# Will this change to a Trainium2 kernel pass its check?

The kernel runs 3 model parts in a row (opt350, modernb, gemma1b) on the 8 cores of one Trainium2 chip. It is written with Tile and Bass and kept as a source tree under src/, which a build step joins into one file. The check builds it, runs it in the instruction-level simulator with the race detector on, and compares the outputs with a reference. The source before the change passes.

## The change

~~~diff
--- a/src/gemma1b/cache.py
+++ b/src/gemma1b/cache.py
@@ -25,9 +25,9 @@
     t.keys_turned += ends
 def clear_new(cx, t):
     pool = cx.pool
-    for tile in (t.parts, t.xg, t.part4, t.high, t.low, t.sum8):
+    t.cleared = pool.do(pool.eng.memset(t.sum8[:], 0.0))
+    for tile in (t.xg, t.part4, t.high, t.low, t.parts):
         pool.do(pool.eng.memset(tile[:], 0.0))
-    t.cleared = pool.last()
     pool.do(pool.eng.memset(t.tail[:, 1:128], OUT))
     pool.do(pool.eng.memset(t.tail[:, 0:1], 0.0))
 def clear_values(cx, t, ready):
@@ -37,8 +37,9 @@
         pool.do(pool.eng.memset(t.v[:, s, BLK, :], 0.0))
 def gains(cx, t):
     dve = cx.dve
-    dve.see(t.gain_in, t.cleared)
+    dve.see(t.gain_in)
     dve.tick(dve.eng.tensor_scalar_add(t.gain4[:], t.gain4[:], 1.0))
+    dve.see(t.cleared)
     with cx.nc.allow_low_precision(reason="a single one and zeros"):
         dve.tick(dve.eng.tensor_reduce(t.sum8[:, 0:16], cx.ident[:].rearrange("p (r c) -> p c r", c=16), X, ALU.add))
     dve.tick(dve.eng.tensor_reduce(t.sum4[:], cx.ident32[:].rearrange("p (b q) -> p q b", q=32), X, ALU.add))
--- a/src/gemma1b/layer.py
+++ b/src/gemma1b/layer.py
@@ -38,7 +38,6 @@
 def mlp_weights(cx, g, m):
     plan.mlp_load(cx, g, EARLY, [m.up_free], cx.sp.pid == 0)
     plan.mlp_load(cx, g, (("wgate", 0, 9), ("wup", 0, 9)), [m.up_free], cx.sp.pid != 0)
-    plan.mlp_load(cx, g, (("wdown", 0, 8),), [m.picked], cx.sp.pid != 0)
 def small(cx, g):
     cache.clear_new(cx, g)
     g.weighted = factor_weights(cx, g)
@@ -61,7 +60,7 @@
         value = new_value(cx, g, v, [])
         mix = att.weigh(cx, g, r, duo, shifted, [value, *g.values])
         load_table(cx, Gelu)
-        plan.mlp_load(cx, g, BEHIND_X2, [project(cx, g, g.w, [mix])], cx.sp.pid == 0)
+        plan.mlp_load(cx, g, BEHIND_X2, [project(cx, g, g.w, [mix])])
 def feed(cx, g):
     with section(cx, "gemma1b_mlp"):
         down(cx, g, g.w, [hidden(cx, g, g.w)])
~~~

## Review

The diff alters clear_new, gains and two mlp_load calls. This look reads src/gemma1b/cache.py from its top, where the first hunks lie. The question is which lines wait on t.cleared, and in what order the pool engine clears t.tail and t.parts.

~~~text
$ cat -n src/gemma1b/cache.py | sed -n '1,75p'
1	from concourse import mybir
2	from src.common.consts import OUT, ROW, columns
3	from src.common.rings import as_bf16
4	from src.gemma1b.config import BLK, OWN
5	ALU = mybir.AluOpType
6	X = mybir.AxisListType.X
7	TURNS = [(s, f, b) for s in range(OWN) for f in (0, 1) for b in range(BLK)]
8	def turn_keys(cx, t, *lanes):
9	    pe, ring = cx.pe, cx.ring
10	    out = t.kT[:].rearrange("p s f b c -> p (s f b c)")
11	    r, duo = ring.take(pe)
12	    ends = []
13	    for half, lane in enumerate(lanes):
14	        lo = t.turned_keys
15	        blocks = TURNS[lo:lo + 8]
16	        t.turned_keys += len(blocks)
17	        bank = as_bf16(duo)[:, half * 1024:half * 1024 + 128 * len(blocks)]
18	        for i, (s, f, b) in enumerate(blocks):
19	            pe.see(t.staged[s])
20	            last = pe.eng.transpose(bank[:, i * 128:(i + 1) * 128], t.kst[s][:, b, f * 128:(f + 1) * 128], cx.ident[:])
21	        lane.see(pe.tick(last))
22	        cut = out[:, lo * 128:(lo + len(blocks)) * 128]
23	        ends.append(lane.tick(lane.eng.copy(cut, bank) if lane is cx.act else lane.eng.tensor_copy(cut, bank)))
24	    ring.give(r, *ends)
25	    t.keys_turned += ends
26	def clear_new(cx, t):
27	    pool = cx.pool
28	    for tile in (t.parts, t.xg, t.part4, t.high, t.low, t.sum8):
29	        pool.do(pool.eng.memset(tile[:], 0.0))
30	    t.cleared = pool.last()
31	    pool.do(pool.eng.memset(t.tail[:, 1:128], OUT))
32	    pool.do(pool.eng.memset(t.tail[:, 0:1], 0.0))
33	def clear_values(cx, t, ready):
34	    pool = cx.pool
35	    pool.see(*ready)
36	    for s in range(OWN):
37	        pool.do(pool.eng.memset(t.v[:, s, BLK, :], 0.0))
38	def gains(cx, t):
39	    dve = cx.dve
40	    dve.see(t.gain_in, t.cleared)
41	    dve.tick(dve.eng.tensor_scalar_add(t.gain4[:], t.gain4[:], 1.0))
42	    with cx.nc.allow_low_precision(reason="a single one and zeros"):
43	        dve.tick(dve.eng.tensor_reduce(t.sum8[:, 0:16], cx.ident[:].rearrange("p (r c) -> p c r", c=16), X, ALU.add))
44	    dve.tick(dve.eng.tensor_reduce(t.sum4[:], cx.ident32[:].rearrange("p (b q) -> p q b", q=32), X, ALU.add))
45	    at = ROW["gemma1b_g_a"][0]
46	    dve.tick(dve.eng.tensor_scalar_add(t.gain[:].rearrange("p n j -> p (n j)"), cx.vcols[:, at:at + 36], 1.0))
47	    for h in range(5):
48	        dve.tick(dve.eng.tensor_copy(t.gqk[:, h, :], columns(cx, "gemma1b_g_qn" if h < 4 else "gemma1b_g_kn")))
~~~

Lines 28 to 32 show that t.parts was the first tile cleared and t.sum8 the last before t.cleared; t.tail comes later, and line 40 is a wait on t.cleared; t.parts has no reader there. This look opens src/gemma1b/layer.py, named by the diff. The question is where clear_new, gains and mlp_weights run, and who touches t.parts, t.xg and the wdown pieces.

~~~text
$ cat -n src/gemma1b/layer.py | sed -n '1,75p'
1	from concourse import mybir
2	from src.common.section import section
3	from src.common.ahead import load_table
4	from src.gemma1b import attention as att
5	from src.gemma1b import cache, plan
6	from src.gemma1b.finish import finish, residual
7	from src.gemma1b.heads import heads, new_value
8	from src.gemma1b.heads import project as project_tokens
9	from src.gemma1b.heads import weights as factor_weights
10	from src.gemma1b.mlp import down, hidden
11	from src.gemma1b.project import project
12	from src.modernb import plan as modernb_plan
13	Exp = mybir.ActivationFunctionType.Exp
14	Gelu = mybir.ActivationFunctionType.Gelu_apprx_tanh
15	def keys(cx, g, s, after):
16	    g.staged[s] = cx.stream.load(*plan.cache(cx, "k", s, g.kst[s][:]), after=after)
17	def values(cx, g, s, after=()):
18	    g.values.append(cx.stream.load(*plan.cache(cx, "v", s, g.v[:, s, 0:17, :]), after=after))
19	def turn_waiting(cx, g):
20	    cache.turn_keys(cx, g, cx.act, cx.dve)
21	def turn_norming(cx, g):
22	    for lanes in ((cx.act, cx.act), (cx.act, cx.act), (cx.act, cx.act), (cx.act,)):
23	        cache.turn_keys(cx, g, *lanes)
24	def key_weights(cx, g, m, t, sent):
25	    modernb_plan.load(cx, m, 3, [sent])
26	    g.w.update(cx.stream.run(plan.projections(cx, g, ("wk", "wv")), after=[t.up_free], cond=cx.sp.pid == 0))
27	def clear(cx, g, t):
28	    cache.clear_values(cx, g, [t.wo_free])
29	def first_values(cx, g):
30	    with section(cx, "gemma1b_values"):
31	        values(cx, g, 0, g.keys_turned)
32	def attention_weights(cx, g, m, t, sent):
33	    modernb_plan.load(cx, m, 4, [sent])
34	    g.w.update(cx.stream.run(plan.projections(cx, g, ("wq",)), after=[t.down_free], cond=cx.sp.pid == 0))
35	    values(cx, g, 1)
36	    g.w["wo"] = cx.stream.load(*plan.rows(cx, "w_o", g.wo[:]), after=[m.kv_used])
37	EARLY, BEFORE_X2, BEHIND_X2 = (("wgate", 0, 6),), (("wgate", 6, 9), ("wup", 0, 9)), (("wdown", 0, 8),)
38	def mlp_weights(cx, g, m):
39	    plan.mlp_load(cx, g, EARLY, [m.up_free], cx.sp.pid == 0)
40	    plan.mlp_load(cx, g, (("wgate", 0, 9), ("wup", 0, 9)), [m.up_free], cx.sp.pid != 0)
41	    plan.mlp_load(cx, g, (("wdown", 0, 8),), [m.picked], cx.sp.pid != 0)
42	def small(cx, g):
43	    cache.clear_new(cx, g)
44	    g.weighted = factor_weights(cx, g)
45	    cache.gains(cx, g)
46	def tokens(cx, g, m):
47	    with section(cx, "gemma1b_tokens"):
48	        projected = project_tokens(cx, g, g.w, m.y1T, [m.picked])
49	        marks = heads(cx, g, m.y1T, projected)
50	        plan.mlp_load(cx, g, BEFORE_X2, [marks[0]], cx.sp.pid == 0)
51	def attention(cx, g):
52	    with section(cx, "gemma1b_attention"):
53	        load_table(cx, Exp)
54	        q = g.got[:, 0:16].rearrange("p (f h c) -> p f h c", f=2, h=4)
55	        k, v = (g.got[:, at:at + 4].rearrange("p (f c) -> p f c", f=2) for at in (16, 20))
56	        x = g.got[:, 24:36].rearrange("p (j c) -> p j c", j=6)
57	        cx.dve.tick(cx.dve.eng.tensor_copy(g.x[:, 0:6, :], x))
58	        cx.dve.tick(cx.dve.eng.tensor_copy(g.x[:, 6:9, :], x[:, 0:3, :]))
59	        r, duo, full = att.scores(cx, g, q, k, g.keys_turned)
60	        shifted = att.peak(cx, g, duo, full)
61	        value = new_value(cx, g, v, [])
62	        mix = att.weigh(cx, g, r, duo, shifted, [value, *g.values])
63	        load_table(cx, Gelu)
64	        plan.mlp_load(cx, g, BEHIND_X2, [project(cx, g, g.w, [mix])], cx.sp.pid == 0)
65	def feed(cx, g):
66	    with section(cx, "gemma1b_mlp"):
67	        down(cx, g, g.w, [hidden(cx, g, g.w)])
68	def last(cx, g):
69	    with section(cx, "gemma1b_residual"):
70	        rest = residual(cx, g)
71	    with section(cx, "gemma1b_finish"):
72	        finish(cx, g, rest)
~~~

Lines 42 to 45 put factor_weights between clear_new and gains; lines 38 to 41 and 64 give the wdown loads with their conditions; users of t.parts and t.xg are not shown there. Hazards: cleared tiles read before a wait, and wdown landing on live memory or in a stuck queue. This look opens src/gemma1b/plan.py from the import on line 5. The question is what mlp_load does without a condition.

~~~text
$ cat -n src/gemma1b/plan.py | sed -n '1,80p'
1	from types import SimpleNamespace
2	from src.common.arena import F32
3	from src.gemma1b.config import BLK, D, E, HID, HID4, KT, OUT4, OWN, TOK
4	SMALL = 4608
5	def place(cx):
6	    m = cx.mem
7	    t = SimpleNamespace(w={}, turned_keys=0, keys_turned=[], staged={}, values=[])
8	    t.kT = m.place("g_kT", "east", 0, [128, OWN, 2, BLK, 128])
9	    t.kst = [m.place(f"g_kst{s}", "eastmid", 17408 + 8704 * s, [128, BLK, E]) for s in range(OWN)]
10	    t.v = m.place("g_v", "eastmid", 26112, [128, OWN, BLK + 1, E])
11	    t.wgate = m.place("g_wgate", "down", 0, [128, KT, HID])
12	    t.wup = m.place("g_wup", "down", 15552, [128, KT, HID])
13	    view = lambda lo, n: cx.up[:, lo:lo + KT * n].rearrange("p (j c) -> p j c", j=KT)
14	    t.wk, t.wv, t.wq = view(0, E), view(KT * E, E), view(2 * KT * E, 1024)
15	    t.wo = m.place("g_wo", "west", 0, [128, 8, D])
16	    t.wdown = m.place("g_wdown", "west", 27648, [108, 8, D])
17	    t.gain4 = m.place("g_gain4", "const", 2432, [128, OUT4])
18	    at = SMALL
19	    def small(name, shape, dtype=F32):
20	        nonlocal at
21	        size = (4 if dtype is F32 else 2)
22	        for n in shape[1:]:
23	            size *= n
24	        out = m.place(f"g_{name}", "act", at, shape, dtype)
25	        at += -(-size // 32) * 32
26	        return out
27	    bf = cx.ones.dtype
28	    t.pack = small("pack", [128, 8, 36], bf)
29	    t.got = small("got", [128, 36], bf)
30	    t.xq = small("xq", [128, KT, TOK], bf)
31	    t.xsq = small("xsq", [128, KT, TOK])
32	    t.xsum = small("xsum", [128, TOK])
33	    t.xsum6 = small("xsum6", [128, 6, TOK])
34	    t.part6 = small("part6", [128, 6, TOK])
35	    t.parts6 = small("parts6", [96, 3])
36	    t.ms6 = small("ms6", [96, 1])
37	    t.rstd6 = small("rstd6", [96, 1])
38	    t.diag6 = small("diag6", [96, 96])
39	    t.sq6 = small("sq6", [128, 6, 2, TOK])
40	    t.gain = small("gain", [128, 4, KT])
41	    t.gqk = small("gqk", [128, 5, 2])
42	    t.tail = small("tail", [1, 128], bf)
43	    t.x = small("x", [128, KT, OWN])
44	    t.xg1 = small("xg1", [128, KT, OWN])
45	    t.sq = small("sq", [128, KT, OWN])
46	    t.part2 = small("part2", [128, OWN], bf)
47	    t.ms2 = small("ms2", [128, OWN])
48	    t.rstd2 = small("rstd2", [128, OWN])
49	    t.vraw = small("vraw", [128, 2, TOK])
50	    t.qk = small("qk", [128, 5, 2, TOK])
51	    t.turn = small("turn", [128, 5, 2, TOK])
52	    t.turned = small("turned", [128, 5, 2, TOK])
53	    t.peak = small("peak", [128, 8])
54	    t.top = small("top", [8, 1])
55	    t.tops = small("tops", [8, OWN, BLK + 1, 4])
56	    t.pT = small("pT", [128, OWN, BLK + 1, 4], bf)
57	    t.sums = small("sums", [128, 8])
58	    t.rsum = small("rsum", [128, 8])
59	    t.mixT = small("mixT", [128, 8, OWN], bf)
60	    t.y = small("y", [128, KT, OWN])
61	    t.x2 = small("x2", [128, KT, OWN])
62	    t.x2all = small("x2all", [128, 8, KT, OWN])
63	    t.sq2 = small("sq2", [128, 8, KT, OWN])
64	    t.xg = small("xg", [128, KT, 32], bf)
65	    t.part4 = small("part4", [128, 32])
66	    t.high = small("high", [128, KT, 32], bf)
67	    t.low = small("low", [128, KT, 32], bf)
68	    t.ms4 = small("ms4", [128, 1])
69	    t.rstd4 = small("rstd4", [128, 1])
70	    t.sumsq = small("sumsq", [128, 1])
71	    t.gelu = small("gelu", [128, HID4], bf)
72	    t.hid = small("hid", [128, HID4], bf)
73	    t.hidT = small("hidT", [108, 2, 128], bf)
74	    t.part_out = small("part_out", [128, OUT4], bf)
75	    t.parts = small("parts", [128, D], bf)
76	    t.sum8 = small("sum8", [128, 32], bf)
77	    t.sum4 = small("sum4", [128, 32])
78	    t.squares = small("squares", [128, OUT4], bf)
79	    t.yg = small("yg", [128, OUT4])
80	    t.y2 = small("y2", [128, OUT4], bf)
~~~

That read stopped at line 80, so mlp_load stays unseen; it showed g_wdown in region west at 27648, g_wo there at 0, and xg, high, low, parts and sum8 placed in this order in region act, with other tiles between some of them. This look continues plan.py from the mlp_load calls in the diff. The question is how a missing condition is passed on and what rows mlp_load reads on each worker.

~~~text
$ cat -n src/gemma1b/plan.py | sed -n '81,140p'
81	    assert at <= 26176, at
82	    m.expose(t.pack, t.got, t.x2, t.x2all, t.part_out, t.parts, t.y2)
83	    return t
84	def cache(cx, name, s, tile):
85	    return (tile, cx.ins[f"gemma1b_{name}_past"][s, 0, :, :].rearrange("(p b) e -> p b e", b=BLK))
86	def rows(cx, name, tile):
87	    return (tile, cx.ins[f"gemma1b_{name}"][:, :].rearrange("(j p) n -> p j n", p=128))
88	def projections(cx, t, names):
89	    return {n: rows(cx, f"w_{n[1:]}", getattr(t, n)[:]) for n in names}
90	def load_gain(cx, t):
91	    for q in range(4):
92	        src = cx.ins["gemma1b_g_m2"][q * OUT4:(q + 1) * OUT4].unsqueeze(0).to_broadcast([32, OUT4])
93	        cx.sp.eng.dma_start(out=t.gain4[32 * q:32 * q + 32, :], in_=src).then_inc(cx.gain_sem, 16)
94	    t.gain_in = (cx.gain_sem, 64)
95	def mlp_load(cx, t, parts, after, cond=None):
96	    for name, lo, hi in parts:
97	        tile = getattr(t, name)
98	        src = cx.ins[f"gemma1b_w_{name[1:]}"][:, :].rearrange("(a p) n -> p a n", p=tile.shape[0])
99	        t.w[name] = t.w.get(name, []) + cx.stream.load(tile[:, lo:hi, :], src[:, lo:hi, :], after, cond)
100	        after = ()
~~~

Lines 95 to 100 show mlp_load passing tile, rows, after and cond to cx.stream.load and appending its result to t.w[name]; a missing condition becomes None, with the same rows for each worker. This grep follows those names, plus the tiles of clear_new. The question is who touches parts, xg, part4, high, low, sum8, where stream.load and the pool's last and do are defined, and what else lies in west.

~~~text
$ grep -rnE '\b[gt]\.(parts|xg|part4|high|low|sum8|cleared|wdown|tail)\b|def (load|run|do|last|see|tick|section)\b|"west"|weighted|"wdown"|mlp_weights|gemma1b\w*\.small\(|\.small\b' src
src/opt350/plan.py:16:    t.wdown = cx.up[:, 8 * K:16 * K].rearrange("p (j c) -> p j c", j=HT)
src/opt350/plan.py:69:    return {f"wdown{c}": (t.wdown[:, c * 4:(c + 1) * 4, :], w[:, c * 4:(c + 1) * 4, :])}
src/opt350/attention.py:9:    t.low, t.augmented, t.weights, t.peaks = {}, {}, {}, {}
src/opt350/ffn.py:43:            last = pe.eng.matmul(acc[0:OWN, cut], lhsT=t.hidT[:, m, 0:OWN], rhs=t.wdown[:, m, cut], start=False, stop=False)
src/opt350/ffn.py:55:                last = pe.eng.matmul(out, lhsT=t.wdown[:, m, c * 128:(c + 1) * 128], rhs=t.hidT[:, m, OWN:4 * OWN],
src/opt350/scores.py:41:    t.low[i] = dve.tick(dve.eng.tensor_tensor(t.shift[:, i, 1::64], neg, t.shift[:, i, 0::64], ALU.subtract))
src/opt350/scores.py:44:    pe.see(t.low[i], *side.credit)
src/gemma1b/layer.py:37:EARLY, BEFORE_X2, BEHIND_X2 = (("wgate", 0, 6),), (("wgate", 6, 9), ("wup", 0, 9)), (("wdown", 0, 8),)
src/gemma1b/layer.py:38:def mlp_weights(cx, g, m):
src/gemma1b/layer.py:41:    plan.mlp_load(cx, g, (("wdown", 0, 8),), [m.picked], cx.sp.pid != 0)
src/gemma1b/layer.py:44:    g.weighted = factor_weights(cx, g)
src/gemma1b/layer.py:68:def last(cx, g):
src/gemma1b/mlp.py:13:    return dve.tick(dve.eng.tensor_tensor(tokens(t.xg), t.x2all[:], gain, ALU.mult))
src/gemma1b/mlp.py:26:                       t.part4[:, 0:TOK].rearrange("p (r c) -> p r c", r=8), [])
src/gemma1b/mlp.py:34:                last = pe.eng.matmul(duo[rows, b * 512:b * 512 + HID4], lhsT=t.xg[:, j, :],
src/gemma1b/mlp.py:37:                rstd = factor(cx, t, side[:, 0:1], t.part4[:], cx.ones32[:, 0:1], mark)
src/gemma1b/mlp.py:55:    pe.see(w["wdown"], *ready)
src/gemma1b/mlp.py:60:                                 rhs=t.wdown[:, a, q * OUT4:(q + 1) * OUT4], start=a == 0, stop=a == 7)
src/gemma1b/plan.py:15:    t.wo = m.place("g_wo", "west", 0, [128, 8, D])
src/gemma1b/plan.py:16:    t.wdown = m.place("g_wdown", "west", 27648, [108, 8, D])
src/gemma1b/plan.py:42:    t.tail = small("tail", [1, 128], bf)
src/gemma1b/plan.py:64:    t.xg = small("xg", [128, KT, 32], bf)
src/gemma1b/plan.py:65:    t.part4 = small("part4", [128, 32])
src/gemma1b/plan.py:66:    t.high = small("high", [128, KT, 32], bf)
src/gemma1b/plan.py:67:    t.low = small("low", [128, KT, 32], bf)
src/gemma1b/plan.py:75:    t.parts = small("parts", [128, D], bf)
src/gemma1b/plan.py:76:    t.sum8 = small("sum8", [128, 32], bf)
src/gemma1b/plan.py:82:    m.expose(t.pack, t.got, t.x2, t.x2all, t.part_out, t.parts, t.y2)
src/gemma1b/finish.py:8:    high = dve.do(dve.eng.tensor_copy(tokens(t.high), t.x2all[:]))
src/gemma1b/finish.py:9:    low = dve.tick(dve.eng.tensor_tensor(tokens(t.low), t.x2all[:], tokens(t.high), ALU.subtract))
src/gemma1b/finish.py:14:        pieces = [(part, *piece) for part in (t.high, t.low) for piece in pieces if piece[1] < piece[2]]
src/gemma1b/finish.py:30:            last = pe.eng.matmul(duo[rows, b * 512:b * 512 + OUT4], lhsT=t.sum8[:], rhs=t.parts[:, q * OUT4:(q + 1) * OUT4],
src/gemma1b/attention.py:16:                pe.eng.matmul(duo[:, at:at + 4], lhsT=t.tail[:], rhs=cx.ones[0:1, 0:4], start=s == 0, stop=False)
src/gemma1b/cache.py:28:    for tile in (t.parts, t.xg, t.part4, t.high, t.low, t.sum8):
src/gemma1b/cache.py:30:    t.cleared = pool.last()
src/gemma1b/cache.py:31:    pool.do(pool.eng.memset(t.tail[:, 1:128], OUT))
src/gemma1b/cache.py:32:    pool.do(pool.eng.memset(t.tail[:, 0:1], 0.0))
src/gemma1b/cache.py:40:    dve.see(t.gain_in, t.cleared)
src/gemma1b/cache.py:43:        dve.tick(dve.eng.tensor_reduce(t.sum8[:, 0:16], cx.ident[:].rearrange("p (r c) -> p c r", c=16), X, ALU.add))
src/gemma1b/heads.py:54:    dve.see(sums, t.weighted)
(63 lines in all)
~~~

The grep showed dve writing t.xg (mlp.py line 13), t.high and t.low (finish.py lines 8 and 9), and pe reading t.tail (attention.py line 16); it cut off before common, so do, last and load stay unseen. The clears moved behind t.cleared leave these dve writes open. This grep follows pool. The question is which later waits in common name pool progress, and where do and load are defined.

~~~text
$ grep -rnE 'pool\b|def (load|run|do|last|see|tick|section)\b|\.kv_used|\.picked =|m\.picked\b|"west"' src/common
src/common/norm.py:13:    dve, pool = cx.dve, cx.pool
src/common/norm.py:19:    pool.see(dve.tick(dve.eng.tensor_scalar_add(st.var, st.var, eps)))
src/common/norm.py:20:    rstd = pool.do(pool.eng.tensor_tensor(st.rstd, st.var, cx.mhalf[0:st.rows, 0:1], ALU.pow))
src/common/norm.py:21:    return rstd, pool.tick(pool.eng.tensor_scalar(st.off, st.mean, st.rstd, -1.0, op0=ALU.mult, op1=ALU.mult))
src/common/section.py:19:def section(cx, name, closer=None, by_lanes=(), apart=()):
src/common/section.py:20:    nc, closer = cx.nc, closer or cx.pool
src/common/arena.py:14:    "west": (BASE + 120 * K, 51 * K),
src/common/colnorm.py:19:    pe, dve, pool = cx.pe, cx.dve, cx.pool
src/common/colnorm.py:21:    pool.see(dve.tick(dve.eng.tensor_scalar(t.ms[0:n, :], cell, 1.0 / count, eps, op0=ALU.mult, op1=ALU.add)))
src/common/colnorm.py:22:    dve.see(pool.tick(pool.eng.tensor_tensor(t.rstd[0:n, :], t.ms[0:n, :], cx.mhalf[0:n, 0:1], ALU.pow)))
src/common/core.py:12:        self.pool = Lane(tc, nc.gpsimd, "pool")
src/common/core.py:14:        self.lanes = (self.pe, self.act, self.dve, self.pool, self.sp)
src/common/stream.py:15:    def load(self, dst, src, after=(), cond=None):
src/common/stream.py:38:    def run(self, loads, after=(), cond=None):
src/common/lanes.py:7:    def tick(self, inst):
src/common/lanes.py:11:    def last(self):
src/common/lanes.py:13:    def see(self, *marks):
src/common/lanes.py:22:    def do(self, inst):
src/common/consts.py:18:    pool = cx.pool
src/common/consts.py:19:    pool.do(pool.eng.memset(t[:], 0.0))
src/common/consts.py:20:    return pool.tick(pool.eng.affine_select(
src/common/consts.py:24:    pool = cx.pool
src/common/consts.py:26:    cx.marks["ones"] = pool.tick(pool.eng.memset(cx.ones[:], 1.0))
src/common/consts.py:27:    pool.tick(pool.eng.memset(cx.mhalf[:], -0.5))
src/common/consts.py:30:    pool = cx.pool
src/common/consts.py:32:    cx.marks["ones32"] = pool.tick(pool.eng.memset(cx.ones32[:], 1.0))
~~~

The list showed Lane methods in src/common/lanes.py, stream.load and run in src/common/stream.py, a section closer defaulting to pool, and a dve wait on a pool tick in colnorm.py line 22. This look opens lanes.py, named for do, last and see. The question is what pool.do returns, and whether a later pool mark covers the earlier memsets.

~~~text
$ cat -n src/common/lanes.py | sed -n '1,40p'
1	class Lane:
2	    def __init__(self, tc, engine, name):
3	        self.eng = engine
4	        self.sem = tc.alloc_semaphore(name)
5	        self.n = 0
6	        self.seen = {}
7	    def tick(self, inst):
8	        inst.then_inc(self.sem, 1)
9	        self.n += 1
10	        return (self.sem, self.n)
11	    def last(self):
12	        return (self.sem, self.n)
13	    def see(self, *marks):
14	        for mark in marks:
15	            if isinstance(mark, list):
16	                self.see(*mark)
17	                continue
18	            sem, count = mark
19	            if count > self.seen.get(sem.num, 0):
20	                self.eng.wait_ge(sem, count)
21	                self.seen[sem.num] = count
22	    def do(self, inst):
23	        mark = self.tick(inst)
24	        self.see(mark)
25	        return mark
~~~

Among the hazards named are late clears against dve and remote writers of xg, high, low, part4 and parts, and a blocked queue from the wdown load. This look opens src/common/section.py, whose line 20 makes pool the default closer. The question is what a section's end waits on, and whether its lanes are ordered with pool's earlier work.

~~~text
$ cat -n src/common/section.py | sed -n '1,60p'
1	from contextlib import contextmanager
2	def names_in(instructions):
3	    aps = [getattr(a, "bass_ap", None) for i in instructions for a in (*i.ins, *i.outs)]
4	    return {ap.tensor.name for ap in aps if ap is not None}
5	class Open:
6	    def __init__(self, cx, closer):
7	        self.cx, self.closer, self.done, self.count = cx, closer, {}, 0
8	    def close(self, tensors):
9	        self.closer.eng.wait_ge(*self.closer.last()).then_inc(self.cx.fin, 1)
10	        self.count += 1
11	        return self.set(self.count, tensors)
12	    def set(self, count, tensors):
13	        self.done[(self.cx.fin, count)] = [t[:] for t in tensors]
14	        return count
15	    def free(self, marks, *tensors):
16	        self.closer.see(*marks)
17	        self.close(tensors)
18	@contextmanager
19	def section(cx, name, closer=None, by_lanes=(), apart=()):
20	    nc, closer = cx.nc, closer or cx.pool
21	    cx.in_order()
22	    before = {i.name for i in nc.all_instructions()}
23	    state = Open(cx, closer)
24	    with cx.tc.tile_critical(name=name, done=state.done):
25	        entered = state.close([])
26	        yield state
27	        for lane in cx.lanes:
28	            if lane is not closer and lane.n and lane not in apart:
29	                closer.see(lane.last())
30	        seen = names_in(i for i in nc.all_instructions() if i.name not in before)
31	        early = {ap.tensor.name for aps in state.done.values() for ap in aps}
32	        late = [t for t in cx.mem.tensors() if t.name in seen - early]
33	        private = {t.name for t in late if cx.mem.private(t)} | {t.name for t in by_lanes}
34	        state.set(entered, [t for t in late if t.name in private])
35	        state.close([t for t in late if t.name not in private])
36	    cx.in_order()
~~~

lanes.py lines 22 to 25 make pool.do tick, wait for its own mark and return it, so a later pool mark covers every pool.do memset issued before. section.py lines 25 to 35 mark private tensors done at entry and the others after closer waits. This look opens src/common/stream.py for load, listed above. The question is how a load with cond counts and picks a queue.

~~~text
$ cat -n src/common/stream.py | sed -n '1,60p'
1	RING = 16
2	FULL = (14 << 18, 14 << 16)
3	START = (6 << 18, 1 << 19)
4	RUN = 8192
5	def cuts(n, parts):
6	    at = [n * i // parts for i in range(parts + 1)]
7	    return list(zip(at, at[1:]))
8	class Stream:
9	    def __init__(self, tc, lane):
10	        self.lane = lane
11	        self.ring = [tc.alloc_semaphore(f"stream{i}") for i in range(RING)]
12	        self.count = 0
13	        self.flying = []
14	        self.limit, self.size = START
15	    def load(self, dst, src, after=(), cond=None):
16	        self.lane.see(*after)
17	        if len(dst.shape) == 2:
18	            return [self.piece(dst, src, 2 * dst.shape[0] * dst.shape[1], cond)]
19	        rows, tiles, width = dst.shape
20	        marks = []
21	        for left, right in cuts(width, -(-2 * width // RUN)):
22	            size = 2 * rows * tiles * (right - left)
23	            for lo, hi in cuts(tiles, min(-(-size // self.size), tiles)):
24	                piece = (dst[:, lo:hi, left:right], src[:, lo:hi, left:right])
25	                marks.append(self.piece(*piece, size * (hi - lo) // tiles, cond))
26	        return marks
27	    def piece(self, dst, src, size, cond=None):
28	        turn, slot = divmod(self.count, RING)
29	        sem = self.ring[slot]
30	        while self.flying and (len(self.flying) >= RING or sum(n for _, n in self.flying) + size > self.limit):
31	            mark, _ = self.flying.pop(0)
32	            self.lane.see(mark)
33	        self.lane.eng.dma_start(out=dst, in_=src, cond=cond, max_dma_last_dim=RUN).then_inc(sem, 16)
34	        self.count += 1
35	        mark = (sem, 16 * (turn + 1))
36	        self.flying.append((mark, size))
37	        return mark
38	    def run(self, loads, after=(), cond=None):
39	        return {name: self.load(dst, src, after, cond) for name, (dst, src) in loads.items()}
~~~

stream.py lines 27 to 37 use one lane and a ring of 16 semaphores, and cond leaves the counting alone; removing the wdown load also removes the sp lane's wait on m.picked, so a later load with no wait may have leaned on it. This grep follows those names. The question is where picked is set, and who uses west.

~~~text
$ grep -rnE '\.picked|mlp_weights|load_gain\(|gemma1b\.[a-z_]+|layer\.small|\.small\(cx|"west"|g_layer|attention_weights|first_values|factor\(|colnorm' src
src/main.py:2:from src.gemma1b.config import SHARDS as GEMMA
src/gemma1b/layer.py:6:from src.gemma1b.finish import finish, residual
src/gemma1b/layer.py:7:from src.gemma1b.heads import heads, new_value
src/gemma1b/layer.py:8:from src.gemma1b.heads import project as project_tokens
src/gemma1b/layer.py:9:from src.gemma1b.heads import weights as factor_weights
src/gemma1b/layer.py:10:from src.gemma1b.mlp import down, hidden
src/gemma1b/layer.py:11:from src.gemma1b.project import project
src/gemma1b/layer.py:29:def first_values(cx, g):
src/gemma1b/layer.py:32:def attention_weights(cx, g, m, t, sent):
src/gemma1b/layer.py:38:def mlp_weights(cx, g, m):
src/gemma1b/layer.py:41:    plan.mlp_load(cx, g, (("wdown", 0, 8),), [m.picked], cx.sp.pid != 0)
src/gemma1b/layer.py:48:        projected = project_tokens(cx, g, g.w, m.y1T, [m.picked])
src/gemma1b/mlp.py:3:from src.gemma1b.config import D, EPS, HID, KT, OUT4, OWN, HID4, TOK
src/gemma1b/mlp.py:4:from src.gemma1b.rms import sum_squares
src/gemma1b/mlp.py:14:def factor(cx, t, cell, left, right, *ready):
src/gemma1b/mlp.py:37:                rstd = factor(cx, t, side[:, 0:1], t.part4[:], cx.ones32[:, 0:1], mark)
src/gemma1b/project.py:3:from src.gemma1b.config import D, KT, OWN
src/gemma1b/project.py:4:from src.gemma1b.rms import by_gain, inverse_rms, sum_squares
src/gemma1b/rms.py:2:from src.common.colnorm import spread_power
src/gemma1b/rms.py:3:from src.gemma1b.config import EPS
src/gemma1b/plan.py:3:from src.gemma1b.config import BLK, D, E, HID, HID4, KT, OUT4, OWN, TOK
src/gemma1b/plan.py:15:    t.wo = m.place("g_wo", "west", 0, [128, 8, D])
src/gemma1b/plan.py:16:    t.wdown = m.place("g_wdown", "west", 27648, [108, 8, D])
src/gemma1b/plan.py:90:def load_gain(cx, t):
src/gemma1b/finish.py:2:from src.gemma1b.config import KT, OUT4
src/gemma1b/finish.py:3:from src.gemma1b.mlp import QUARTERS, factor, tokens
src/gemma1b/finish.py:37:    dve.see(factor(cx, t, x2[:, 512:513], t.sum4[:], t.sumsq[:], squared), scaled, done)
src/gemma1b/attention.py:2:from src.gemma1b.config import BLK, OWN, SCALE
src/gemma1b/cache.py:4:from src.gemma1b.config import BLK, OWN
src/gemma1b/heads.py:4:from src.gemma1b.config import BLK, D, E, EPS, KT, OWN, TOK
src/modernb/layer.py:70:        m.picked = mlp.down(cx, m, m.w, acc, hid)
src/modernb/mlp.py:41:    cx.act.see(t.picked)
src/modernb/project.py:1:from src.common.colnorm import norm_tiles
src/modernb/plan.py:7:    t.wk = m.place("m_wk", "west", 0, [128, KT, D])
src/modernb/plan.py:8:    t.wv = m.place("m_wv", "west", 9216, [128, KT, D])
src/modernb/plan.py:9:    t.wq = m.place("m_wq", "west", 18432, [128, KT, D])
src/modernb/plan.py:10:    t.wo = m.place("m_wo", "west", 27648, [128, KT, D])
src/modernb/plan.py:11:    t.wdown = m.place("m_wdown", "west", 36864, [128, HT, D])
src/schedule.py:34:            gemma_plan.load_gain(cx, g)
src/schedule.py:58:        gemma.first_values(cx, g)
(43 lines in all)
~~~

g_wdown at 27648 in west lies over m_wo (27648) and m_wdown (36864) of modernb; modernb/layer.py line 70 sets m.picked from mlp.down, and layer.py line 48 passes it to project_tokens. The list points to src/schedule.py. The question is which sp loads follow mlp_weights, and where small stands relative to exchanges.

~~~text
$ cat -n src/schedule.py | sed -n '1,80p'
1	from src.common import exchange
2	from src.common.arena import BF, F32
3	from src.common.consts import build_consts32, place_consts
4	from src.common.core import Core
5	from src.common.rings import Side
6	from src.common.section import section
7	from src.gemma1b import layer as gemma
8	from src.gemma1b import plan as gemma_plan
9	from src.modernb import layer as modernb
10	from src.modernb import plan as modernb_plan
11	from src.opt350 import layer as opt
12	from src.opt350 import plan as opt_plan
13	def gathered(cx, name, rows, width):
14	    tile = cx.nc.dram_tensor(name, [8 * rows, width], BF)
15	    return tile, [[tile[r * rows:(r + 1) * rows, :]] for r in range(1, 8)]
16	def store(cx, out, own, tile, rows):
17	    cx.nc.sync.dma_start(out=out[0:rows, :], in_=own[:])
18	    cx.nc.sync.dma_start(out=out[rows:8 * rows, :], in_=tile[rows:8 * rows, :], cond=cx.sp.pid == 0)
19	def run(tc, ins, outs):
20	    nc = tc.nc
21	    cx = Core(tc, ins, outs)
22	    cx.side = Side(cx.duos[3])
23	    cx.stat = cx.mem.place("stat", "const", 7168, [128, 64], F32)
24	    place_consts(cx)
25	    t, m, g = opt_plan.place(cx), modernb_plan.place(cx), gemma_plan.place(cx)
26	    y0_in, y0_slots = gathered(cx, "y0_in", 96, 1024)
27	    y1_in, y1_slots = gathered(cx, "y1_in", 48, 768)
28	    acc = cx.duos[3]
29	    flat = lambda x: x[:, :, :].rearrange("p a c -> p (a c)")
30	    with exchange.alltoall(cx, t.heads[:], t.mixT[:], "R p (S c) -> S p R c"):
31	        with section(cx, "opt350_heads"):
32	            opt.begin(cx, t)
33	            modernb.begin(cx, m)
34	            gemma_plan.load_gain(cx, g)
35	            build_consts32(cx)
36	            opt.heads(cx, t)
37	    tokens = [[flat(t.x1P[:, d, 4 * h:4 * h + 4, :]) for d in range(3)] for h in (0, 1)]
38	    with exchange.four(cx, tokens[0] + tokens[1]) as peers:
39	        modernb.constants(cx, m, lambda: opt.open_project(cx, t), lambda: opt.spread_gains(cx, t), lambda sent: (
40	            t.w.update(cx.stream.run(opt_plan.down_loads(cx, t, 1), [sent])), modernb.weights(cx, m, 1, [])))
41	        opt.project(cx, t)
42	        for h in (0, 1):
43	            peers.send(tokens[h], [flat(t.x1T[:, 4 * h:4 * h + 4, :])] * 3, h == 1)
44	    with exchange.four(cx, [flat(x) for half in t.part_in for x in half]) as peers:
45	        opt.up_own(cx, t, lambda sent: (gemma.keys(cx, g, 0, [sent, t.east_free]), gemma.keys(cx, g, 1, [t.wo_free]),
46	                                        modernb.weights(cx, m, 2, [])))
47	        opt.peers(cx, t, lambda: gemma.clear(cx, g, t))
48	        peers.send([flat(x) for x in t.part_in[0]], [flat(x) for x in t.part_out[0]], False)
49	        opt.peers_rest(cx, t)
50	        peers.send([flat(x) for x in t.part_in[1]], [flat(x) for x in t.part_out[1]], True)
51	        modernb.slots(cx, m)
52	    pieces = lambda x: [flat(x[:, 6 * h:6 * h + 6, :]) for h in (0, 1)]
53	    links = {-2: ([flat(m.kv[0])], [flat(m.last)]), -1: (pieces(m.kv[1]), pieces(m.mine)),
54	             1: (pieces(m.kv[2]), pieces(m.mine)), 2: ([flat(m.kv[3])], [flat(m.first)])}
55	    with exchange.neighbours(cx, links):
56	        opt.down_own(cx, t, lambda sent: gemma.key_weights(cx, g, m, t, sent), lambda: gemma.turn_waiting(cx, g),
57	                     lambda: gemma.turn_norming(cx, g))
58	        gemma.first_values(cx, g)
59	        modernb.keys(cx, m, t.y0, t.y0_marks, lambda: opt.rest(cx, t))
60	    modernb.queries(cx, m, lambda sent: gemma.attention_weights(cx, g, m, t, sent))
61	    with exchange.to_zero(cx, y0_slots, [t.y0[:]], long=True):
62	        modernb.windows(cx, m, acc)
63	    modernb.attention(cx, m, acc)
64	    with exchange.from_zero(cx, g.got[:], [g.pack[:, r, :] for r in range(8)]):
65	        modernb.feed(cx, m, acc, lambda: gemma.small(cx, g), lambda: gemma.mlp_weights(cx, g, m))
66	        gemma.tokens(cx, g, m)
67	    with exchange.to_zero(cx, y1_slots, [m.y1[:]], long=True):
68	        modernb.out(cx, m, acc)
69	    x2 = g.x2[:].rearrange("p j c -> p (j c)")
70	    with exchange.gather(cx, g.x2all[:].rearrange("p r j c -> p r (j c)"), x2, "R p c -> S p R c"):
71	        gemma.attention(cx, g)
72	    store(cx, outs[0], t.y0, y0_in, 96)
73	    store(cx, outs[1], m.y1, y1_in, 48)
74	    quarter = [slice(288 * q, 288 * q + 288) for q in range(4)]
75	    with exchange.to_zero(cx, [[g.parts[16 * r:16 * r + 16, cut] for cut in quarter] for r in range(1, 8)],
76	                          [g.part_out[32 * q:32 * q + 16, :] for q in range(4)], last=True):
77	        gemma.feed(cx, g)
78	    gemma.last(cx, g)
79	    for q, cut in enumerate(quarter):
80	        (nc.sync, nc.scalar)[q % 2].dma_start(out=outs[2][:, cut], in_=g.y2[32 * q:32 * q + 16, :])
~~~

schedule.py lines 64 to 77 put small and mlp_weights into modernb.feed, then tokens, then attention inside the x2all gather, then feed inside the send of parts; load_gain stands earlier, at line 34. Heads.py line 54 is a dve wait on t.weighted, and this look opens that file. The question is whether weighted is a pool mark, and where m.picked is awaited.

~~~text
$ cat -n src/gemma1b/heads.py | sed -n '1,80p'
1	from concourse import mybir
2	from src.common.consts import column
3	from src.common.matmul import standing
4	from src.gemma1b.config import BLK, D, E, EPS, KT, OWN, TOK
5	ALU = mybir.AluOpType
6	X = mybir.AxisListType.X
7	Square = mybir.ActivationFunctionType.Square
8	N = 6 * TOK
9	def weights(cx, t):
10	    pool = cx.pool
11	    for i, (v, qk) in enumerate(((0.0, 1.0 / E), (1.0 / D, EPS / D), (EPS, EPS * EPS))):
12	        pool.do(pool.eng.memset(t.parts6[0:N, i:i + 1], qk))
13	        pool.do(pool.eng.memset(t.parts6[0:TOK, i:i + 1], v))
14	    return pool.last()
15	def project(cx, t, w, y1T, ready):
16	    pe, dve, ring = cx.pe, cx.dve, cx.ring
17	    dve.see(*ready)
18	    gain = lambda lo, hi: t.gain[:, 0, lo:hi].unsqueeze(2).to_broadcast([128, hi - lo, TOK])
19	    dve.tick(dve.eng.tensor_tensor(t.xq[:, 0:6, :], y1T[:], gain(0, 6), ALU.mult))
20	    pe.see(dve.tick(dve.eng.tensor_tensor(t.xq[:, 6:9, :], y1T[:, 0:3, :], gain(6, 9), ALU.mult)))
21	    r, duo = ring.take(pe)
22	    col = 0
23	    for name, tiles in (("wv", 2), ("wq", 8), ("wk", 2)):
24	        pe.see(w[name])
25	        full = standing(cx, duo[:, col:], getattr(t, name), t.xq, tiles, TOK)
26	        col += tiles * TOK
27	    dve.tick(dve.eng.tensor_tensor(t.xsq[:, 0:6, :], y1T[:], y1T[:], ALU.mult))
28	    dve.do(dve.eng.tensor_tensor(t.xsq[:, 6:9, :], y1T[:, 0:3, :], y1T[:, 0:3, :], ALU.mult))
29	    dve.do(dve.eng.tensor_reduce(t.xsum[:], t.xsq[:].rearrange("p j c -> p c j"), X, ALU.add))
30	    summed = dve.tick(dve.eng.tensor_copy(t.xsum6[:], t.xsum[:].unsqueeze(1).to_broadcast([128, 6, TOK])))
31	    return r, duo, full, summed
32	def heads(cx, t, y1T, projected):
33	    pe, act, dve, pool, ring = cx.pe, cx.act, cx.dve, cx.pool, cx.ring
34	    r, duo, full, summed = projected
35	    raw = duo[:, 0:2 * N].rearrange("p (h f c) -> p h f c", h=6, f=2)
36	    act.see(full)
37	    squared = act.tick(act.eng.activation(t.sq6[:], raw, Square))
38	    by_core = lambda x: x.rearrange("p a (r c) -> p a r c", r=8)
39	    x = t.pack[:, :, 24:36].rearrange("p r (j c) -> p j r c", j=6)
40	    read = act.tick(act.eng.copy(t.vraw[:], raw[:, 0]))
41	    copied = act.tick(act.eng.copy(x, by_core(y1T[:])))
42	    dve.see(squared)
43	    part = dve.tick(dve.eng.tensor_reduce(t.part6[:], t.sq6[:].rearrange("p h f c -> p h c f"), X, ALU.add))
44	    dve.see(read)
45	    qk = raw[:, 1:6]
46	    gain = t.gqk[:].unsqueeze(3).to_broadcast([128, 5, 2, TOK])
47	    dve.do(dve.eng.tensor_tensor(t.qk[:], qk, gain, ALU.mult))
48	    s, cells = ring.take(pe)
49	    pe.see(summed)
50	    pe.eng.matmul(cells[0:N, 0:1], lhsT=t.xsum6[:].rearrange("p h c -> p (h c)"), rhs=cx.ones32[:, 0:1], start=True, stop=True)
51	    pe.see(part)
52	    sums = pe.tick(pe.eng.matmul(cells[0:N, 1:2], lhsT=t.part6[:].rearrange("p h c -> p (h c)"), rhs=cx.ones32[:, 0:1],
53	                                 start=True, stop=True, skip_group_check=True))
54	    dve.see(sums, t.weighted)
55	    dve.do(dve.eng.tensor_scalar(t.ms6[:], cells[0:N, 0:1], t.parts6[0:N, 1:2], t.parts6[0:N, 2:3], op0=ALU.mult, op1=ALU.add))
56	    pool.see(dve.tick(dve.eng.tensor_scalar(t.ms6[:], cells[0:N, 1:2], t.parts6[0:N, 0:1], t.ms6[:], op0=ALU.mult, op1=ALU.add)))
57	    factor = pool.tick(pool.eng.tensor_tensor(t.rstd6[:], t.ms6[:], cx.mhalf[0:N, 0:1], ALU.pow))
58	    dve.do(dve.eng.tensor_scalar_mul(t.turn[:], t.qk[:], column(cx, "gemma1b_sin")))
59	    cos = column(cx, "gemma1b_cos")
60	    dve.tick(dve.eng.scalar_tensor_tensor(t.turned[:, :, 0, :], t.qk[:, :, 0, :], cos, t.turn[:, :, 1, :],
61	                                          op0=ALU.mult, op1=ALU.subtract))
62	    dve.tick(dve.eng.scalar_tensor_tensor(t.turned[:, :, 1, :], t.qk[:, :, 1, :], cos, t.turn[:, :, 0, :],
63	                                          op0=ALU.mult, op1=ALU.add))
64	    dve.see(factor)
65	    pe.see(dve.tick(dve.eng.tensor_scalar_mul(t.diag6[:], cx.ident32[0:N, 0:N], t.rstd6[:, 0:1])))
66	    dve.see(pe.tick(pe.eng.matmul(cells[:, 512:512 + N], lhsT=cx.ones32[0:N, :], rhs=t.diag6[:], start=True, stop=True)))
67	    wide = by_core(cells[:, 512:512 + N].rearrange("p (h c) -> p h c", h=6))
68	    for f in (0, 1):
69	        out = t.pack[:, :, 8 * f:8 * f + 8].rearrange("p r (h c) -> p h r c", h=4)
70	        dve.tick(dve.eng.tensor_tensor(out, by_core(t.turned[:, 0:4, f, :]), wide[:, 1:5], ALU.mult))
71	    last = []
72	    dve.see(copied)
73	    for at, src, h in ((16, t.turned[:, 4, :, :], 5), (20, t.vraw, 0)):
74	        out = t.pack[:, :, at:at + 4].rearrange("p r (f c) -> p f r c", f=2)
75	        factor = wide[:, h].unsqueeze(1).to_broadcast([128, 2, 8, OWN])
76	        last.append(dve.tick(dve.eng.tensor_tensor(out, by_core(src[:]), factor, ALU.mult)))
77	    ring.give(r, last[1], copied)
78	    ring.give(s, last[1])
79	    return last[1], copied
80	def new_value(cx, t, v, ready):
~~~

heads.py lines 10 to 14 and 54 answer the question: weights does pool.do memsets behind clear_new, returns pool.last as t.weighted, and dve waits on it; line 17 puts the m.picked wait on dve. What attention's project returns, and how exchange signals, were not opened. Does the changed kernel pass?

## Verdict

1. The change makes t.cleared the mark of the sum8 memset alone, lets gain4 be updated before that wait, and moves wdown of the workers other than worker 1 behind the attention projection.
2. gains writes sum8 after dve.see(t.cleared), so that pair stays ordered. gain4 needs gain_in, which is still awaited; the pool lines of clear_new and clear_values do not write gain4.
3. xg, part4, high, low and parts: t.cleared covered them before. Now lanes.py lines 22 to 25 make every pool.do wait for itself, heads.weights runs later on pool (layer.py 43 to 44), and dve waits on its mark at heads.py 54. This precedes the dve writes of xg, high and low. Remote parts are sent in the exchange after the x2all gather (schedule.py 70 to 77), likely after that wait.
4. g_wdown at 27648 in west lies over m_wo and m_wdown. m.picked guarded it before; now the mark of project does. dve waits on m.picked (heads.py 17), and pe waits on a later dve tick (line 20), before attention. The mark of project was not read; worker 1 already relied on it.
5. Queue: stream.load calls its lane's see outside cond, so the other workers already made the late wait. The ring counts stay regular, and t.w["wdown"] holds the single load's marks. The lost sp wait on m.picked precedes BEFORE_X2, whose marks[0] is a later dve tick.
6. The heaviest risk is step 4; it likely holds.

Forecast: passes.

## The check

~~~text
tile_stack_opt350_modernb_gemma1b.py: 49 modules, 2235 lines
Relative error of output 0 in the simulator: 3.932e-03
Relative error of output 1 in the simulator: 6.187e-03
Relative error of output 2 in the simulator: 8.826e-03
1 passed
~~~

## What the pass rests on

The changed kernel passed, as judged. The dve wait on t.cleared in gains directly guards the sum8 write against its memset, while heads.py line 54 and line 64 both cover the clears of xg, high and low. This look opens src/modernb/layer.py, which set m.picked at line 70. The question is whether small runs inside one section there, with no pool wait on dve between clear_new and gains.

~~~text
$ cat -n src/modernb/layer.py | sed -n '45,90p'
45	        m.pad = cx.pool.tick(cx.pool.eng.memset(m.pT[:, 1152:1216], 0.0))
46	        m.opened = scores.open_scores(cx, m, [])
47	        open_sum(cx, m, acc, [])
48	        window.cut(cx, cx.act, m, 6, 6, [0])
49	        keys = [window.cut(cx, cx.dve, m, 0, 6, [0, 2, 3]), window.cut(cx, cx.act, m, 0, 6, [1, 4])]
50	        m.kv_free = [keys, window.cut(cx, cx.act, m, 6, 6, [1, 2, 3, 4])]
51	def attention(cx, m, acc):
52	    with section(cx, "modernb_attention"):
53	        scores.close_scores(cx, m, m.opened, [m.kv_free[0], m.q_mark])
54	        scores.lower(cx, m)
55	        v = []
56	        probs = open_probs(cx, m, lambda: v.append(window.values(cx, m, 0, acc, [m.kv_free[1]])))
57	        aug = scores.shift(cx, m, acc, v)
58	        r, duo = cx.ring.take(cx.pe)
59	        v.append(window.values(cx, m, 1, duo, []))
60	        cx.ring.give(r, v[1])
61	        p = close_probs(cx, m, probs, aug)
62	        load_table(cx, Gelu)
63	        m.heads_free = add_heads(cx, m, m.w, acc, mix(cx, m, [*p, *v, m.pad]))
64	        m.h2_mark = second_norm(cx, m, acc, m.heads_free)
65	def feed(cx, m, acc, first, loads):
66	    with section(cx, "modernb_mlp"):
67	        first()
68	        hid = mlp.gate_up(cx, m, m.w, [m.h2_mark])
69	        m.up_free = cx.pe.last()
70	        m.picked = mlp.down(cx, m, m.w, acc, hid)
71	        loads()
72	def out(cx, m, acc):
73	    with section(cx, "modernb_out"):
74	        mlp.turn_out(cx, m, [mlp.keep(cx, m, acc)])
~~~

modernb/layer.py lines 66 to 67 answer the question: feed calls first() directly after opening modernb_mlp, and schedule.py line 65 passes small there. In the lines read, dve gets no pool mark between clear_new and gains. This patch takes away the t.cleared wait. Does the race detector then report sum8?

The wait dve.see(t.cleared) in gains orders dve's tensor_reduce into sum8[:, 0:16] behind pool's memset of the whole sum8 tile. t.cleared is the mark of that memset, so this count decides that pair. The later dve wait on t.weighted in heads.py line 54 comes after the write and cannot order it. Without the wait, two engines write the same bytes of g_sum8 with nothing between them, which should be a data race even where the simulated timing leaves the right values.

~~~diff
--- a/src/gemma1b/cache.py
+++ b/src/gemma1b/cache.py
@@ -39,7 +39,6 @@
     dve = cx.dve
     dve.see(t.gain_in)
     dve.tick(dve.eng.tensor_scalar_add(t.gain4[:], t.gain4[:], 1.0))
-    dve.see(t.cleared)
     with cx.nc.allow_low_precision(reason="a single one and zeros"):
         dve.tick(dve.eng.tensor_reduce(t.sum8[:, 0:16], cx.ident[:].rearrange("p (r c) -> p c r", c=16), X, ALU.add))
     dve.tick(dve.eng.tensor_reduce(t.sum4[:], cx.ident32[:].rearrange("p (b q) -> p q b", q=32), X, ALU.add))
~~~

The check should fail with a data race reported by the race detector in g_sum8, between pool's memset in clear_new and dve's tensor_reduce in gains; the build itself likely succeeds.

~~~text
tile_stack_opt350_modernb_gemma1b.py: 49 modules, 2234 lines
E   concourse.bass_interp.WorkerRaceCondition: Worker process crashed during simulation: 1 (exit code 1), 4 (exit code 1), 7 (exit code 1)
E   Worker 1 raised bass_rust.RaceCondition: Single-core race (core 0)
E   WRITE(timed_kernel/g_sum8_258) without proper synchronization with prior op WRITE(timed_kernel/g_sum8_258) which is Pool instruction #58, but this WRITE is only synchronized with Pool instructions through #57.
E   Prior Instruction I-8770 :  PL Memset wait:S[fin]>=24 out=[dt.bfloat16@timed_kernel/g_sum8_258_set:[[32, 128], [1, 32]]] mode=Const constant=0  update:S[pool]++1 layer=timed_kernel
E   Current Instruction I-8800 : DVE TensorReduce wait:S[fin]>=24 out=[dt.bfloat16@timed_kernel/g_sum8_258_set:[[32, 128], [1, 16]]] in=[dt.bfloat16@timed_kernel/ident_95_set:[[128, 128], [1, 16], [16, 8]]] op=AluOpType.add axis=AxisListType.X  update:S[dve]++1 layer=timed_kernel
E   Prior WRITE AP: PhysicalAccessPattern(ap=[[32, 128], [1, 32]], offset=0, dtype=dt.bfloat16, dynamic_ap_info=None, memref='timed_kernel/g_sum8_258', memsetref='timed_kernel/g_sum8_258_set', shape_register=None, bass_ap=None)
E   Current WRITE AP: PhysicalAccessPattern(ap=[[32, 128], [1, 16]], offset=0, dtype=dt.bfloat16, dynamic_ap_info=None, memref='timed_kernel/g_sum8_258', memsetref='timed_kernel/g_sum8_258_set', shape_register=None, bass_ap=None)
E   Shadow view of prior WRITE:1541
E   Shadow view of current WRITE:1551
E   Prior Instruction Traceback:
E     File "test_sim_stack_opt350_modernb_gemma1b.py", line 1161, in test_tile_stack_opt350_modernb_gemma1b
E       _rtest()
E     File "test_sim_stack_opt350_modernb_gemma1b.py", line 867, in test_tile_stack_opt350_modernb_gemma1b
E       _ret = tile_stack_opt350_modernb_gemma1b_kernel(tc, ins, outs)
E     File "src/main.py:8, in tile_stack_opt350_modernb_gemma1b_kernel
E       schedule__run(tc, ins, outs)
E     File "src/schedule.py:65, in schedule__run
E       modernb_layer__feed(cx, m, acc, lambda: gemma1b_layer__small(cx, g), lambda: gemma1b_layer__mlp_weights(cx, g, m))
E     File "src/modernb/layer.py:67, in modernb_layer__feed
E       first()
E     File "src/schedule.py:65, in <lambda>
E       modernb_layer__feed(cx, m, acc, lambda: gemma1b_layer__small(cx, g), lambda: gemma1b_layer__mlp_weights(cx, g, m))
E     File "src/gemma1b/layer.py:42, in gemma1b_layer__small
E       gemma1b_cache__clear_new(cx, g)
E     File "src/gemma1b/cache.py:28, in gemma1b_cache__clear_new
E       t.cleared = pool.do(pool.eng.memset(t.sum8[:], 0.0))
E   Current Instruction Traceback:
E     File "test_sim_stack_opt350_modernb_gemma1b.py", line 1161, in test_tile_stack_opt350_modernb_gemma1b
E       _rtest()
E     File "test_sim_stack_opt350_modernb_gemma1b.py", line 867, in test_tile_stack_opt350_modernb_gemma1b
E       _ret = tile_stack_opt350_modernb_gemma1b_kernel(tc, ins, outs)
E     File "src/main.py:8, in tile_stack_opt350_modernb_gemma1b_kernel
E       schedule__run(tc, ins, outs)
E     File "src/schedule.py:65, in schedule__run
E       modernb_layer__feed(cx, m, acc, lambda: gemma1b_layer__small(cx, g), lambda: gemma1b_layer__mlp_weights(cx, g, m))
E     File "src/modernb/layer.py:67, in modernb_layer__feed
E       first()
E     File "src/schedule.py:65, in <lambda>
E       modernb_layer__feed(cx, m, acc, lambda: gemma1b_layer__small(cx, g), lambda: gemma1b_layer__mlp_weights(cx, g, m))
E     File "src/gemma1b/layer.py:44, in gemma1b_layer__small
...
E     File "src/gemma1b/cache.py:43, in gemma1b_cache__gains
E       dve.tick(dve.eng.tensor_reduce(t.sum8[:, 0:16], cx.ident[:].rearrange("p (r c) -> p c r", c=16), gemma1b_cache__X, gemma1b_cache__ALU.add))
E   caused by RuntimeError: in instruction I-8800: OpDebugInfo(OpDebugInfoData { op_name: None, tensorizer_id: None, filename: Some("tile_stack_opt350_modernb_gemma1b.py"), lineno: Some(865), bass_funcname: Some("gemma1b_cache__gains"), kernel_name: Some("test_tile_stack_opt350_modernb_gemma1b:timed_kernel"), 
E   (The other workers' errors are in this exception's `raised`, and on stderr.)
1 failed
~~~

## Why

In src/gemma1b/cache.py the changed clear_new sets t.cleared to the pool mark of the g_sum8 memset, and gains makes dve wait on it before its tensor_reduce writes g_sum8. With that wait removed, the race detector raised RaceCondition between those two writes: dve was synchronized with Pool instructions through #57, and the memset was #58. The memsets of xg, part4, high, low and parts precede t.weighted, on which dve waits at heads.py line 54; no run isolates what orders them. Workers other than worker 1 now load wdown behind the mark returned by project instead of m.picked; no run isolates that either. Carried away: in these runs the dve write to g_sum8 held where dve first waited on the mark of its pool memset, and raced where that wait was removed.

Read before the verdict: src/gemma1b/cache.py:1-75, src/gemma1b/layer.py:1-75, src/gemma1b/plan.py:1-80, src/gemma1b/plan.py:81-140, src/common/lanes.py:1-40, src/common/section.py:1-60, src/common/stream.py:1-60, src/schedule.py:1-80, src/gemma1b/heads.py:1-80.
